# Will this change to a Trainium2 kernel pass its check?

The kernel runs 3 model parts in a row (gpt2xl, stablelm, starcoder3) on the 8 cores of one Trainium2 chip. It is written with Tile and Bass and kept as a source tree under src/, which a build step joins into one file. The check builds it, runs it in the instruction-level simulator with the race detector on, and compares the outputs with a reference. The source before the change passes.

## The change

~~~diff
--- a/src/common/consts.py
+++ b/src/common/consts.py
@@ -12,9 +12,6 @@
     g.affine_select(m.mask_kq, m.mask_kq, [[1, 128]], ALU.is_ge, NEVER, base=0, channel_multiplier=-1)
     g.memset(m.ones, 1.0)
     g.memset(m.minus_half, -0.5)
-    g.memset(m.V[:, :, :, 64:65], 1.0)
-    for t in m.KTr:
-        m.nc.vector.memset(t[64:65, :, :], 1.0)
 def rows(queue, stage, vector, at, n):
     full = n // 128
     queue.dma_start(stage[at:at + full, :], vector[0:full * 128].rearrange("(r c) -> r c", c=128))
--- a/src/gpt2xl/down.py
+++ b/src/gpt2xl/down.py
@@ -1,11 +1,18 @@
-from src.common import flip, gemm
+from src.common import flip
 from src.gpt2xl import config as c
 def run(m, s, b, banks):
+    nc, at, hid = m.nc, 128 * (b % 3), m.hid[b // 3]
     for n, (a, size) in enumerate(c.CHUNKS):
-        bank = banks[n]
-        ps = bank.f32[:, 0:size]
-        at = 128 * (b % 3)
-        pairs = [(m.hid[b // 3][0:c.frows(f), f, at:at + 128], m.wdn[0:c.frows(f), f, a:a + size]) for f in range(c.FT)]
-        mark = gemm.chain(m, s, ps, bank, pairs)
-        flip.copied(m, s, (m.dve, m.act)[n % 2], m.part[b][:, a:a + size], ps, mark, bank)
+        m.pe.wait(*banks[n].freed)
+        for f in range(6):
+            nc.tensor.matmul(banks[n].f32[:, 0:size], hid[:, f, at:at + 128], m.wdn[:, f, a:a + size], start=f == 0, stop=False)
+    marks = []
+    for n, (a, size) in enumerate(c.CHUNKS):
+        rows = slice(32 * n, 32 * n + 32)
+        marks.append(m.pe.tick(nc.tensor.matmul(banks[n].f32[:, 0:size], hid[rows, 6, at:at + 128], m.wdn6[rows, :], start=False, stop=True,
+                                                tile_position=(32 * n, 0))))
+        s.last(m.pe, banks[n].f32)
+    s.last(m.pe, hid, m.wdn, m.wdn6)
+    for n, (a, size) in enumerate(c.CHUNKS):
+        flip.copied(m, s, (m.dve, m.act)[n % 2], m.part[b][:, a:a + size], banks[n].f32[:, 0:size], marks[n], banks[n])
 
--- a/src/gpt2xl/front.py
+++ b/src/gpt2xl/front.py
@@ -1,38 +1,37 @@
 from src.common import consts
 from src.common.lines import section
 from src.gpt2xl import config as c
-from src.gpt2xl import loads, norm1, qkv, vectors
-ORDER = "C0 C1 T0 C2 V0 T1 V1 C3 T2 V2 Q00 C4 T3 Q01 C5 T4 K00 V3 K01 T5 V4 Q10 V5 Q11 K10 K11".split()
+from src.gpt2xl import loads, norm1, pads, qkv, vectors
+ORDER = "S0 S1 C0 T0 S2 C1 T1 S3 C2 T2 S4 C3 T3 V0 V1 V2 S5 C4 T4 Q00 Q01 C5 T5 K00 K01 V3 V4 V5 Q10 Q11 K10 K11".split()
 def run(m):
     with section(m, "front") as s:
-        x = [loads.x(m, s, b) for b in range(3)]
+        x = [loads.x(m, s, b) for b in range(c.BLOCKS)]
         m.pid = m.nc.sync.partition_id()
-        w = {"V": loads.heads(m, s, m.wv, "w_v")}
-        x.append(loads.x(m, s, 3))
-        w["Q"] = loads.heads(m, s, m.wq, "w_q")
-        x.append(loads.x(m, s, 4))
+        w = {n: loads.heads(m, s, t, "w_" + n.lower()) for n, t in (("V", m.wv), ("Q", m.wq))}
         stage, bv = vectors.of_heads(m, s)
-        centred, turned, xhat_free, used, cols = {}, {}, {}, 0, None
+        w["K"] = loads.heads(m, s, m.wk, "w_k")
+        g_a = consts.turned(m, s, m.stage1, m.cols1, 0, 26, m.bank[4])
+        scaled, centred, turned, xhat_free, used, cols = {}, {}, {}, {}, 0, None
         for step in ORDER:
             b = int(step[1])
-            if step[0] == "C":
-                centred[b] = norm1.centre(m, s, b, x[b], xhat_free.get(b - 3))
-                if b == 0:
-                    w["K"] = loads.heads(m, s, m.wk, "w_k")
-                    x.append(loads.x(m, s, 5))
+            if step[0] == "S":
+                scaled[b] = norm1.statistics(m, s, b, x[b], centred.get(b - 2))
+                if b == 5:
+                    pads.attention(m, s)
+            elif step[0] == "C":
+                centred[b] = norm1.centre(m, s, b, scaled[b], xhat_free.get(b - 3))
                 if b == 5:
                     vectors.rest(m, s)
                     loads.big(m, s, centred[5])
-                continue
-            if step[0] == "T":
-                turned[b], xhat_free[b] = norm1.turn(m, s, b, centred[b])
-                continue
-            bank, used = m.bank[4 + used % 4], used + 1
-            if step[0] == "V":
-                qkv.values(m, s, b, bank, w["V"], bv, *turned[b])
-                continue
-            cols = cols or consts.turned(m, s, m.stage1b, m.cols1, 26, 4, bank, stage)
-            ready = [mark for i in range(3) for mark in turned[3 * b + i]]
-            wt, dst, bias = (m.wq, m.QT, 26) if step[0] == "Q" else (m.wk, m.KTr, 28)
-            qkv.heads(m, s, wt, dst, bias, b, int(step[2]), bank, w[step[0]], cols, *ready)
+            elif step[0] == "T":
+                turned[b], xhat_free[b] = norm1.turn(m, s, b, centred[b], g_a)
+            else:
+                bank, used = m.bank[4 + used % 4], used + 1
+                if step[0] == "V":
+                    qkv.values(m, s, b, bank, w["V"], bv, *turned[b])
+                    continue
+                cols = cols or consts.turned(m, s, m.stage1b, m.cols1, 26, 4, bank, stage)
+                ready = [mark for i in range(3) for mark in turned[3 * b + i]]
+                wt, dst, bias = (m.wq, m.QT, 26) if step[0] == "Q" else (m.wk, m.KTr, 28)
+                qkv.heads(m, s, wt, dst, bias, b, int(step[2]), bank, w[step[0]], cols, *ready)
 
--- a/src/gpt2xl/loads.py
+++ b/src/gpt2xl/loads.py
@@ -7,8 +7,10 @@
     w = m.ins["gpt2xl_" + name]
     return m.stream.load(s, dst, tiled(dst[:, :, 0:192], w[:, bass.ds(m.pid * 192, 192)]) + tiled(dst[:, :, 192:256], w[:, 1536:1600]))
 def big(m, s, *x_read):
-    for dst, name in ((m.wup, "w_up"), (m.wdn, "w_down")):
-        m.stream.load(s, dst, tiled(dst, m.ins["gpt2xl_" + name]))
+    m.stream.load(s, m.wup, tiled(m.wup, m.ins["gpt2xl_w_up"]))
+    w = m.ins["gpt2xl_w_down"]
+    m.stream.load(s, m.wdn, tiled(m.wdn, w[0:768, :]))
+    m.stream.load(s, m.wdn6, [(m.wdn6[32 * n:32 * n + 32, :], w[768:800, 400 * n:400 * n + 400]) for n in range(4)])
     m.stream.load(s, m.wo, tiled(m.wo, m.ins["gpt2xl_w_o"]), *x_read)
 def owned(m, s):
     parts = []
--- a/src/gpt2xl/norm1.py
+++ b/src/gpt2xl/norm1.py
@@ -1,17 +1,18 @@
 from src.common import flip, norm
 from src.gpt2xl import config as c
-def centre(m, s, b, loaded, xhat_free):
-    x, mv, st = m.xt[b], m.mv[b % 2], m.st[b % 2]
-    mark = norm.scales(m, s, mv, c.EPS, norm.stats(m, s, x, c.CHUNKS, st, mv, (loaded,)))
-    return norm.centred(m, s, m.dve, m.xhat[b % 3], x, mv, mark, xhat_free)
+def statistics(m, s, b, loaded, mv_free):
+    mv = m.mv[b % 2]
+    return norm.scales(m, s, mv, c.EPS, norm.stats(m, s, m.xt[b], c.CHUNKS, m.st[b % 2], mv, (loaded, mv_free)))
+def centre(m, s, b, scaled, xhat_free):
+    return norm.centred(m, s, m.dve, m.xhat[b % 3], m.xt[b], m.mv[b % 2], scaled, xhat_free)
 def columns(m, gain, bias):
     return [lambda k, r, at=at: m.cols1[0:r, at + k:at + k + 1] for at in (gain, bias)]
-def turn(m, s, b, mark):
+def turn(m, s, b, mark, cols):
     banks = [m.bank[2 * (b % 2)], m.bank[2 * (b % 2) + 1]]
     tiles = [(128 * k, c.krows(k)) for k in range(c.KT)]
     ps = flip.transposes(m, s, m.xhat[b % 3], tiles, banks, 8, mark)
     gains, biases = columns(m, 0, 13)
     at = 128 * (b % 3)
     dst = lambda k: m.hT[b // 3][0:c.krows(k), k, at:at + 128]
-    return flip.scaled(m, s, ps, dst, gains, biases, first=m.act), ps[-1][1]
+    return flip.scaled(m, s, ps, dst, gains, biases, cols, first=m.act), ps[-1][1]
 
--- /dev/null
+++ b/src/gpt2xl/pads.py
@@ -0,0 +1,26 @@
+from src.gpt2xl import config as c
+def first(m):
+    for t in (m.wq, m.wk, m.wv, *m.hT):
+        m.nc.gpsimd.memset(t[64:128, 12, :], 0.0)
+def attention(m, s):
+    g = m.nc.gpsimd
+    m.pool.settle()
+    for t in (*m.QT, *m.KTr):
+        m.pool.tick(g.memset(t[64:128, :, :], 0.0))
+    m.pool.settle()
+    for t in m.KTr:
+        m.pool.tick(g.memset(t[64:65, :, :], 1.0))
+    m.pool.settle()
+    m.pool.tick(g.memset(m.V[:, :, :, 64:65], 1.0))
+    s.last(m.pool, m.V, *m.QT, *m.KTr)
+def later(m, s):
+    m.pool.settle()
+    for t in (m.wo, m.wup):
+        m.pool.tick(m.nc.gpsimd.memset(t[64:128, 12, :], 0.0))
+    s.last(m.pool, m.wo, m.wup)
+def repeated(m, s):
+    m.pool.settle()
+    src = m.wup[:, :, 768:800].unsqueeze(2).to_broadcast([128, c.KT, 4, 32])
+    m.pool.tick(m.nc.gpsimd.tensor_copy(m.wup6.rearrange("p k (g n) -> p k g n", g=4), src))
+    s.last(m.pool, m.wup, m.wup6)
+
--- a/src/gpt2xl/plan.py
+++ b/src/gpt2xl/plan.py
@@ -16,15 +16,17 @@
     m.xhat2 = p("xhat2", "F", 7680, [112, c.D])
     m.h2own = [p(f"h2own{h}", "F", 10880 + 1248 * h, [128, c.KT, 48]) for h in range(2)]
     m.part = [p(f"part{b}", "F", 3200 * b, [128, c.D]) for b in range(c.BLOCKS)]
-    m.QT = [p(f"QT{h}", "G", 3072 * h, [65, c.SLOTS, c.HALF]) for h in range(2)]
-    m.KTr = [p(f"KTr{h}", "G", 6144 + 3072 * h, [65, c.SLOTS, c.HALF]) for h in range(2)]
+    m.QT = [p(f"QT{h}", "G", 3072 * h, [128, c.SLOTS, c.HALF]) for h in range(2)]
+    m.KTr = [p(f"KTr{h}", "G", 6144 + 3072 * h, [128, c.SLOTS, c.HALF]) for h in range(2)]
     m.V = p("V", "G", 12288, [128, c.BLOCKS, c.SLOTS, 65])
     m.hid = [p(f"hid{h}", "G", 5376 * h, [128, c.FT, c.HALF]) for h in range(2)]
     m.y0 = p("y0own", "G", 10752, [112, c.D])
     m.xres = p("xres", "H", 0, [112, c.D], F32)
     m.wo = p("wo", "A", 0, [128, c.KT, c.D])
     m.wup = p("wup", "B", 0, [128, c.KT, c.FF])
-    m.wdn = p("wdn", "B", 20800, [128, c.FT, c.D])
+    m.wdn = p("wdn", "B", 20800, [128, 6, c.D])
+    m.wdn6 = p("wdn6", "B", 40000, [128, 400])
+    m.wup6 = p("wup6", "F", 13408, [128, c.KT, 128])
     m.xown = p("xown", "D", 0, [112, c.D])
     m.rowb = p("rowb", "D", 3200, [112, c.D])
     m.rowd = p("rowd", "G", 10752, [112, c.D])
@@ -36,5 +38,5 @@
     m.mx = p("mx", "K", 1760, [128, 3, 2], F32)
     m.negm = p("negm", "K", 2432, [128, c.SLOTS, c.BLOCKS])
     m.rinv = [p(f"rinv{i}", "K", at, [128, 3], F32) for i, at in enumerate((2496, 2240))]
-    m.bv = p("bv", "K", 2528, [1, 256])
+    m.bv = p("bv", "K", 2528, [128, 256])
 
--- a/src/gpt2xl/project.py
+++ b/src/gpt2xl/project.py
@@ -14,6 +14,8 @@
     return mark
 def turned(m, s, banks):
     nc, n = m.nc, 112
+    pad = m.pool.tick(nc.gpsimd.memset(m.mixT[64:128, 12, :], 0.0))
+    s.last(m.pool, m.mixT)
     flat = m.mixown.rearrange("p r f -> p (r f)")
     ps = flip.transposes(m, s, flat, [(128 * k, 128) for k in range(12)], banks, 8)
     last = banks[1].bf16[0:64, 4 * n:5 * n]
@@ -22,13 +24,13 @@
     a = flip.copied(m, s, m.dve, m.mixT[:, 0:8, :], banks[0].bf16[:, 0:8 * n].rearrange("p (k t) -> p k t", t=n), ps[0][1], banks[0])
     b = flip.copied(m, s, m.act, m.mixT[:, 8:12, :], banks[1].bf16[:, 0:4 * n].rearrange("p (k t) -> p k t", t=n), mark, banks[1])
     b = flip.copied(m, s, m.act, m.mixT[0:64, 12, :], last, mark, banks[1])
-    return a, b
+    return a, b, pad
 def multiply(m, s, ready, banks):
     nc = m.nc
     for n, (a, size) in enumerate(c.CHUNKS):
         bank = banks[n]
         ps = bank.f32[0:112, 0:size]
-        pairs = [(m.mixT[0:c.krows(k), k, :], m.wo[0:c.krows(k), k, a:a + size]) for k in range(c.KT)]
+        pairs = [(m.mixT[:, k, :], m.wo[:, k, a:a + size]) for k in range(c.KT)]
         m.dve.wait(gemm.chain(m, s, ps, bank, pairs, *ready))
         mark = m.dve.tick(nc.vector.tensor_tensor(m.xres[:, a:a + size], ps, m.xres[:, a:a + size], ALU.add))
         bank.freed = (mark,)
--- a/src/gpt2xl/qkv.py
+++ b/src/gpt2xl/qkv.py
@@ -7,8 +7,7 @@
     ps = bank.f32[:, 0:c.HALF]
     m.pe.wait(*ready, *bank.freed)
     for k in range(c.KT):
-        r = c.krows(k)
-        inst = nc.tensor.matmul(ps, w[0:r, k, 128 * mt:128 * mt + 128], m.hT[half][0:r, k, :], start=k == 0, stop=k == c.KT - 1)
+        inst = nc.tensor.matmul(ps, w[:, k, 128 * mt:128 * mt + 128], m.hT[half][:, k, :], start=k == 0, stop=k == c.KT - 1)
     mark = m.pe.tick(inst)
     col, t = m.cols1[:, bias + mt:bias + mt + 1], dst[half]
     m.act.wait(mark, *ready)
@@ -25,13 +24,12 @@
     ps = bank.f32[:, 0:256]
     m.pe.wait(*ready, *bank.freed)
     for k in range(c.KT):
-        r = c.krows(k)
-        nc.tensor.matmul(ps, m.hT[b // 3][0:r, k, 128 * (b % 3):128 * (b % 3) + 128], m.wv[0:r, k, :], start=k == 0, stop=False)
-    mark = m.pe.tick(nc.tensor.matmul(ps, m.ones[0:1, :], m.bv, start=False, stop=True))
-    m.dve.wait(mark)
-    d = m.dve.tick(nc.vector.tensor_copy(m.V[:, b, :, 0:64], ps.rearrange("p (s e) -> p s e", s=c.SLOTS)))
+        inst = nc.tensor.matmul(ps, m.hT[b // 3][:, k, 128 * (b % 3):128 * (b % 3) + 128], m.wv[:, k, :], start=k == 0, stop=k == c.KT - 1)
+    m.dve.wait(m.pe.tick(inst), *ready)
+    heads = lambda t: t.rearrange("p (s e) -> p s e", s=c.SLOTS)
+    d = m.dve.tick(nc.vector.tensor_tensor(m.V[:, b, :, 0:64], heads(ps), heads(m.bv), ALU.add))
     bank.freed = (d,)
-    s.last(m.pe, m.hT[b // 3], m.wv, m.ones, m.bv, bank.f32)
-    s.last(m.dve, bank.f32, m.V)
+    s.last(m.pe, m.hT[b // 3], m.wv, bank.f32)
+    s.last(m.dve, bank.f32, m.V, m.bv)
     return d
 
--- a/src/gpt2xl/scores.py
+++ b/src/gpt2xl/scores.py
@@ -17,7 +17,7 @@
         used += 1
         m.pe.wait(*ready, *bank.freed)
         last = kh == half
-        inst = nc.tensor.matmul(bank.f32[:, 0:n], m.QT[half][0:64, slot, 128 * i:128 * i + 128], m.KTr[kh][0:64, slot, 0:n], start=True, stop=not last)
+        inst = nc.tensor.matmul(bank.f32[:, 0:n], m.QT[half][:, slot, 128 * i:128 * i + 128], m.KTr[kh][:, slot, 0:n], start=True, stop=not last)
         if last:
             inst = nc.tensor.matmul(bank.f32[:, n - 128:n], m.ident, m.mask_qk, start=False, stop=True)
         m.dve.wait(m.pe.tick(inst))
--- a/src/gpt2xl/up.py
+++ b/src/gpt2xl/up.py
@@ -5,16 +5,17 @@
 def run(m, s, half, banks, after_first=None):
     nc = m.nc
     for f in range(c.FT):
-        r, bank = c.frows(f), banks[(c.FT * half + f) % len(banks)]
-        ps = bank.f32[0:r, 0:c.HALF]
-        pairs = [(m.wup[0:c.krows(k), k, 128 * f:128 * f + r], m.h2T[half][0:c.krows(k), :, k, :]) for k in range(c.KT)]
+        bank = banks[(c.FT * half + f) % len(banks)]
+        ps = bank.f32[:, 0:c.HALF]
+        w = m.wup[:, :, 128 * f:128 * f + 128] if f < 6 else m.wup6
+        pairs = [(w[:, k, :], m.h2T[half][:, :, k, :]) for k in range(c.KT)]
         read = gemm.chain(m, s, ps, bank, pairs)
         if after_first and not f:
             after_first(read)
         m.act.wait(read)
-        dst = m.hid[half][0:r, f, :].rearrange("p (b o a) -> p o b a", b=3, o=8)
+        dst = m.hid[half][:, f, :].rearrange("p (b o a) -> p o b a", b=3, o=8)
         mark = m.act.tick(nc.scalar.activation(dst, ps.rearrange("p (o b a) -> p o b a", o=8, b=3), ACT.Gelu_apprx_tanh,
-                                               bias=m.cols1[0:r, 56 + f:57 + f]))
+                                               bias=m.cols1[:, 56 + f:57 + f]))
         bank.freed = (mark,)
         s.last(m.act, bank.f32, m.hid[half], m.cols1)
     return read
--- a/src/gpt2xl/vectors.py
+++ b/src/gpt2xl/vectors.py
@@ -14,12 +14,14 @@
     i, pid = m.ins, m.nc.scalar.partition_id()
     stage = m.stream.load(s, m.stage1b, heads(m, 0, i["gpt2xl_b_q"], pid) + heads(m, 1, i["gpt2xl_b_k"], pid), by=m.act)
     v = i["gpt2xl_b_v"]
-    bv = m.stream.load(s, m.bv, [(m.bv[:, 0:192], v[bass.ds(pid * 192, 192)][None, :]), (m.bv[:, 192:256], v[1536:1600][None, :])], by=m.act)
+    wide = lambda ap: ap[None, :].partition_broadcast(128)
+    bv = m.stream.load(s, m.bv, [(m.bv[:, 0:192], wide(v[bass.ds(pid * 192, 192)])), (m.bv[:, 192:256], wide(v[1536:1600]))], by=m.act)
     return stage, bv
 def rest(m, s):
     i, parts = m.ins, []
     for name, at, n in (("g_m", 0, c.D), ("b_m", 13, c.D), ("b_up", 26, c.FF)):
         parts += row_parts(m.stage1c, i["gpt2xl_" + name], at, n)
+    parts[-1:] = [(m.stage1c[32:33, a:a + 32], i["gpt2xl_b_up"][768:800][None, :]) for a in range(0, 128, 32)]
     m.stream.load(s, m.stage1c, parts)
     parts = []
     for name, at, n in (("stablelm_g_m", 0, 2048), ("stablelm_b_m", 16, 2048), ("starcoder3_g_a", 32, 3072), ("starcoder3_b_a", 56, 3072)):
--- a/src/schedule.py
+++ b/src/schedule.py
@@ -1,7 +1,7 @@
 from src.common import consts
 from src.common.lines import section
 from src.common.stream import tiled
-from src.gpt2xl import attention, down, exchanges, finish, front, loads, norm2, project, up, vectors
+from src.gpt2xl import attention, down, exchanges, finish, front, loads, norm2, pads, project, up, vectors
 from src.gpt2xl import config as c1
 from src.stablelm import config as c2
 from src.stablelm import down as down2
@@ -25,7 +25,7 @@
     consts.pick(m, scratch[:, 0:128].rearrange("p (r a) -> p r a", r=8))
     constants3.pick8(m, scratch[0:64, 128:192].rearrange("p (r a) -> p r a", r=8))
     constants3.make(m)
-    consts.columns(m, m.stage1, m.cols1, 26, 0)
+    pads.first(m)
 def gpt2xl_attention(m):
     front.run(m)
     with section(m, "own") as s:
@@ -37,6 +37,7 @@
         s.last(m.pool, m.mixown, m.mix24)
         m.pool.settle()
         constants3.signed_sine(m, s)
+        pads.later(m, s)
         staged = consts.turned(m, s, m.stage1c, m.cols1, 30, 33, m.bank[6])
         consts.turned(m, s, m.stage2, m.cols2, 0, 80, m.bank[7])
         project.residual(m, s, staged, rows)
@@ -48,7 +49,9 @@
 def gpt2xl_middle(m):
     with section(m, "project") as s:
         rowd = loads.bias_down(m, s)
-        mark = project.multiply(m, s, project.turned(m, s, m.bank[0:2]), m.bank[2:6])
+        mixT = project.turned(m, s, m.bank[0:2])
+        pads.repeated(m, s)
+        mark = project.multiply(m, s, mixT, m.bank[2:6])
         ready = norm2.run(m, s, mark, m.bank[6:8] + m.bank[0:2])
         norm2.with_bias(m, s, (rowd,), ready)
     exchanges.gather_h2(m)
~~~

## Review

The change touches tile placement, padding memsets, the front order and the down projection. Which regions and offsets do the tiles of src/gpt2xl/plan.py occupy, before the change enlarges QT, KTr, bv and adds wdn6 and wup6?

~~~text
$ cat -n src/gpt2xl/plan.py | sed -n '1,39p'
1	from src.common.arena import F32
2	from src.gpt2xl import config as c
3	def place(m):
4	    p = m.arena.place
5	    m.hT = [p(f"hT{h}", "D", h * 9984, [128, c.KT, c.HALF]) for h in range(2)]
6	    m.h2T = [p(f"h2T{h}", "D", h * 9984, [128, 8, c.KT, 48]) for h in range(2)]
7	    m.recv = [p(f"recv{b}", "D", b * 3200, [128, c.D]) for b in range(c.BLOCKS)]
8	    m.wq, m.wk, m.wv = (p(f"w{n}", "E", 6656 * i, [128, c.KT, 256]) for i, n in enumerate("qkv"))
9	    m.xt = [p(f"xt{b}", "A", 3200 * b, [128, c.D]) for b in range(c.BLOCKS)]
10	    m.xhat = [p(f"centred{i}", "F", 3072 + 3200 * i, [128, c.D]) for i in range(3)]
11	    m.PT = [p(f"PT{i}", "F", 7680 + 4608 * i, [128, 6, c.HALF]) for i in range(2)]
12	    m.mix = [p(f"mix{h}", "F", 16896 + 1536 * h, [128, 3, 256]) for h in range(2)]
13	    m.mixown = p("mixown", "F", 0, [112, 8, 192])
14	    m.mix24 = p("mix24", "F", 3072, [112, 8, 64])
15	    m.mixT = p("mixT", "F", 4096, [128, c.KT, 112])
16	    m.xhat2 = p("xhat2", "F", 7680, [112, c.D])
17	    m.h2own = [p(f"h2own{h}", "F", 10880 + 1248 * h, [128, c.KT, 48]) for h in range(2)]
18	    m.part = [p(f"part{b}", "F", 3200 * b, [128, c.D]) for b in range(c.BLOCKS)]
19	    m.QT = [p(f"QT{h}", "G", 3072 * h, [65, c.SLOTS, c.HALF]) for h in range(2)]
20	    m.KTr = [p(f"KTr{h}", "G", 6144 + 3072 * h, [65, c.SLOTS, c.HALF]) for h in range(2)]
21	    m.V = p("V", "G", 12288, [128, c.BLOCKS, c.SLOTS, 65])
22	    m.hid = [p(f"hid{h}", "G", 5376 * h, [128, c.FT, c.HALF]) for h in range(2)]
23	    m.y0 = p("y0own", "G", 10752, [112, c.D])
24	    m.xres = p("xres", "H", 0, [112, c.D], F32)
25	    m.wo = p("wo", "A", 0, [128, c.KT, c.D])
26	    m.wup = p("wup", "B", 0, [128, c.KT, c.FF])
27	    m.wdn = p("wdn", "B", 20800, [128, c.FT, c.D])
28	    m.xown = p("xown", "D", 0, [112, c.D])
29	    m.rowb = p("rowb", "D", 3200, [112, c.D])
30	    m.rowd = p("rowd", "G", 10752, [112, c.D])
31	    m.stage1 = p("stage1", "H", 0, [26, 128])
32	    m.stage1b = p("stage1b", "H", 256, [4, 128])
33	    m.stage1c = p("stage1c", "H", 512, [33, 128])
34	    m.st = [p(f"st{i}", "K", at, [128, 4, 6], F32) for i, at in enumerate((2304, 2112))]
35	    m.mv = [p(f"mv{i}", "K", at, [128, 4], F32) for i, at in enumerate((2400, 2208))]
36	    m.mx = p("mx", "K", 1760, [128, 3, 2], F32)
37	    m.negm = p("negm", "K", 2432, [128, c.SLOTS, c.BLOCKS])
38	    m.rinv = [p(f"rinv{i}", "K", at, [128, 3], F32) for i, at in enumerate((2496, 2240))]
39	    m.bv = p("bv", "K", 2528, [1, 256])
~~~

The plan showed fixed byte placement. Hazards so far: QT, KTr and bv enlarged; wup6 at F 13408; wdn6 at B 40000; mv reuse; removed ones. The plan printed the tile offsets but not KT, FT, FF, SLOTS or CHUNKS. What values do KT, FT, FF, HALF, CHUNKS, krows and frows have in src/gpt2xl/config.py?

~~~text
$ cat -n src/gpt2xl/config.py | sed -n '1,13p'
1	T, D, HD, SLOTS = 768, 1600, 64, 4
2	BLOCKS, HALF = 6, 384
3	KT = 13
4	OWN = 16
5	EPS = 1e-5
6	FF = 800
7	FT = 7
8	CHUNKS = [(n * 400, 400) for n in range(4)]
9	HALVES = [(0, 48), (64, 112)]
10	def krows(k):
11	    return min(128, D - 128 * k)
12	def frows(f):
13	    return min(128, FF - 128 * f)
~~~

The change splits layer-norm statistics from centring, and mv reuse is among the hazards. In src/common/norm.py, which engines run stats, scales and centred, and which waits do they take?

~~~text
$ cat -n src/common/norm.py | sed -n '1,34p'
1	from concourse import mybir
2	ALU = mybir.AluOpType
3	ACT = mybir.ActivationFunctionType
4	def stats(m, s, src, chunks, st, mv, ready, again=0):
5	    nc, n = m.nc, len(chunks)
6	    m.dve.wait(*ready)
7	    for i, (a, size) in enumerate(chunks):
8	        mark = m.dve.tick(nc.vector.bn_stats(st[:, i, :], src[:, a:a + size]))
9	    return aggregate(m, s, st, mv, n, mark, again)
10	def aggregate(m, s, st, mv, n, mark, again=0):
11	    nc = m.nc
12	    m.dve.wait(mark)
13	    if again:
14	        m.dve.wait(m.dve.tick(nc.vector.tensor_copy(st[:, n:n + again, :], st[:, 0:again, :])))
15	    mark = m.dve.tick(nc.vector.bn_aggr(mv[:, 0:2], st[:, 0:n + again, :]))
16	    s.last(m.dve, st, mv)
17	    return mark
18	def scales(m, s, mv, eps, mark):
19	    g, n = m.nc.gpsimd, mv.shape[0]
20	    m.pool.wait(mark)
21	    m.pool.wait(m.pool.tick(g.tensor_scalar(mv[:, 1:2], mv[:, 1:2], eps, None, ALU.add)))
22	    m.pool.wait(m.pool.tick(g.tensor_tensor(mv[:, 2:3], mv[:, 1:2], m.minus_half[0:n, :], ALU.pow)))
23	    mark = m.pool.tick(g.tensor_scalar(mv[:, 3:4], mv[:, 0:1], mv[:, 2:3], -1.0, ALU.mult, ALU.mult))
24	    s.last(m.pool, mv, m.minus_half)
25	    return mark
26	def centred(m, s, line, out, src, mv, *ready):
27	    line.wait(*ready)
28	    if line is m.act:
29	        inst = m.nc.scalar.activation(out, src, ACT.Identity, bias=mv[:, 3:4], scale=mv[:, 2:3])
30	    else:
31	        inst = m.nc.vector.tensor_scalar(out, src, mv[:, 0:1], mv[:, 2:3], ALU.subtract, ALU.mult)
32	    mark = line.tick(inst)
33	    s.last(line, out, src, mv)
34	    return mark
~~~

Open hazards: QT row 64 read by widened scores, h2T rows 64 to 127 at k=12, F 13408, K 2528, tile_position. In src/gpt2xl/scores.py, when is QT row 64 written relative to its readers?

~~~text
$ cat -n src/gpt2xl/scores.py | sed -n '1,80p'
1	from concourse import mybir
2	from src.gpt2xl import config as c
3	ACT = mybir.ActivationFunctionType
4	ALU = mybir.AluOpType
5	AX = mybir.AxisListType
6	def pieces(half):
7	    out = []
8	    for i in range(3):
9	        if half:
10	            out.append((i, 0, c.HALF, 0))
11	        out.append((i, half, 128 * (i + 1), half))
12	    return out
13	def row_max(m, s, slot, half, banks, ready):
14	    nc, used = m.nc, 0
15	    for i, kh, n, col in pieces(half):
16	        bank = banks[used % len(banks)]
17	        used += 1
18	        m.pe.wait(*ready, *bank.freed)
19	        last = kh == half
20	        inst = nc.tensor.matmul(bank.f32[:, 0:n], m.QT[half][0:64, slot, 128 * i:128 * i + 128], m.KTr[kh][0:64, slot, 0:n], start=True, stop=not last)
21	        if last:
22	            inst = nc.tensor.matmul(bank.f32[:, n - 128:n], m.ident, m.mask_qk, start=False, stop=True)
23	        m.dve.wait(m.pe.tick(inst))
24	        out = m.mx[:, i, col:col + 1] if half else m.negm[:, slot, i:i + 1]
25	        mark = m.dve.tick(nc.vector.tensor_reduce(out, bank.f32[:, 0:n], AX.X, ALU.max, negate=not half))
26	        bank.freed = (mark,)
27	        s.last(m.pe, bank.f32, m.QT[half], m.KTr[kh], m.ident, m.mask_qk)
28	        s.last(m.dve, bank.f32, m.negm, m.mx)
29	    if half:
30	        m.dve.wait(mark)
31	        mark = m.dve.tick(nc.vector.tensor_reduce(m.negm[:, slot, 3:6], m.mx, AX.X, ALU.max, negate=True))
32	        s.last(m.dve, m.negm, m.mx)
33	    return mark
34	def max_row(m, s, slot, half, bank, ready):
35	    nc = m.nc
36	    ps = bank.bf16[0:1, 512:896]
37	    m.pe.wait(*ready, *bank.freed)
38	    for i in range(3):
39	        col = 3 * half + i
40	        inst = nc.tensor.transpose(ps[:, 128 * i:128 * i + 128], m.negm[:, slot, col:col + 1], m.ident)
41	    m.act.wait(m.pe.tick(inst))
42	    mark = m.act.tick(nc.scalar.copy(m.QT[half][64:65, slot, :], ps))
43	    bank.freed = (mark,)
44	    s.last(m.pe, bank.f32, m.negm, m.ident)
45	    s.last(m.act, bank.f32, m.QT[half])
46	    return mark
47	def probabilities(m, s, slot, half, PT, banks, row, free):
48	    nc, used = m.nc, 0
49	    m.act.wait(*free)
50	    for j in range(3 * half + 3):
51	        bank = banks[used % len(banks)]
52	        used += 1
53	        d = j - 3 * half
54	        lo = max(0, d) * 128
55	        m.pe.wait(row, *bank.freed)
56	        inst = nc.tensor.matmul(bank.f32[:, lo:c.HALF], m.KTr[j // 3][:, slot, 128 * (j % 3):128 * (j % 3) + 128],
57	                                m.QT[half][:, slot, lo:c.HALF], start=True, stop=d < 0)
58	        if d >= 0:
59	            inst = nc.tensor.matmul(bank.f32[:, lo:lo + 128], m.ident, m.mask_kq, start=False, stop=True)
60	        m.act.wait(m.pe.tick(inst))
61	        mark = m.act.tick(nc.scalar.activation(PT[:, j, lo:c.HALF], bank.f32[:, lo:c.HALF], ACT.Exp, scale=0.125))
62	        bank.freed = (mark,)
63	        s.last(m.pe, bank.f32, m.KTr[j // 3], m.QT[half], m.ident, m.mask_kq)
64	        s.last(m.act, bank.f32, PT)
65	    return mark
66	def mixed(m, s, slot, half, PT, bank, rinv, ready):
67	    nc = m.nc
68	    ps = bank.f32[:, 0:195].rearrange("p (i e) -> p i e", i=3)
69	    m.pe.wait(ready, *bank.freed)
70	    for i in range(3):
71	        b = 3 * half + i
72	        for j in range(b + 1):
73	            inst = nc.tensor.matmul(ps[:, i, :], PT[:, j, 128 * i:128 * i + 128], m.V[:, j, slot, :], start=j == 0, stop=j == b)
74	    pe = m.pe.tick(inst)
75	    m.dve.wait(pe)
76	    m.dve.wait(m.dve.tick(nc.vector.reciprocal(rinv, ps[:, :, 64])))
77	    mark = m.dve.tick(nc.vector.tensor_tensor(m.mix[half][:, :, 64 * slot:64 * slot + 64], ps[:, :, 0:64],
78	                                              rinv.unsqueeze(2).to_broadcast([128, 3, 64]), ALU.mult))
79	    bank.freed = (mark,)
80	    s.last(m.pe, PT, m.V, bank.f32)
~~~

The diff of up.py reads every partition of h2T at k=12, where the plan places h2T over hT in zone D. Which partitions of h2own at k=12 does src/gpt2xl/norm2.py write?

~~~text
$ cat -n src/gpt2xl/norm2.py | sed -n '1,28p'
1	from concourse import mybir
2	from src.common import flip, norm
3	from src.gpt2xl import config as c
4	from src.gpt2xl.norm1 import columns
5	ALU = mybir.AluOpType
6	CUT = 900
7	def run(m, s, stats_mark, banks):
8	    st, mv = m.st[0][0:112, :, :], m.mv[0][0:112, :]
9	    mark = norm.aggregate(m, s, st, mv, 4, stats_mark)
10	    mark = norm.scales(m, s, mv, c.EPS, mark)
11	    ready = [norm.centred(m, s, line, m.xhat2[:, a:b], m.xres[:, a:b], mv, mark)
12	             for line, a, b in ((m.dve, 0, CUT), (m.act, CUT, c.D))]
13	    m.pool.wait(mark)
14	    pad = [m.pool.tick(m.nc.gpsimd.memset(t[64:128, 12, :], 0.0)) for t in m.h2own]
15	    s.last(m.pool, *m.h2own)
16	    tiles = [(128 * k, c.krows(k)) for k in range(c.KT)]
17	    gains, biases = columns(m, 30, 43)
18	    for h, (lo, hi) in enumerate(c.HALVES):
19	        ps = flip.transposes(m, s, m.xhat2[lo:hi, :], tiles, banks[2 * h:2 * h + 2], 9, *ready)
20	        dst = lambda k, t=m.h2own[h]: t[0:c.krows(k), k, :]
21	        flip.scaled(m, s, ps, dst, gains, biases, *pad)
22	    return ready
23	def with_bias(m, s, loaded, ready):
24	    m.pool.settle()
25	    m.pool.wait(*loaded, *ready)
26	    mark = m.pool.tick(m.nc.gpsimd.tensor_tensor(m.xres, m.xres, m.rowd, ALU.add))
27	    s.last(m.pool, m.xres, m.rowd)
28	    return mark
~~~

The plan gave h2own at F 10880 as the source-shaped tile of h2T. Which partitions and k tiles does gather_h2 in src/gpt2xl/exchanges.py move into h2T?

~~~text
$ cat -n src/gpt2xl/exchanges.py | sed -n '1,25p'
1	from src.common import exchange
2	from src.gpt2xl import config as c
3	def scatter_mix(m, half):
4	    lo, hi = c.HALVES[half]
5	    with exchange.opened(m, [m.mixown, m.mix24], sems=2) as cc:
6	        exchange.scatter(m, cc, 0, m.mixown[lo:hi, :, :], m.mix[half][:, :, 0:192], "R (S a) i f -> S (i a) R f")
7	        exchange.scatter(m, cc, 1, m.mix24[lo:hi, :, :], m.mix[half][:, :, 192:256], "R (S a) i f -> S (i a) R f")
8	def gather_h2(m):
9	    with exchange.opened(m, m.h2T, sems=2) as cc:
10	        for h in range(2):
11	            exchange.gather(m, cc, h, m.h2T[h].rearrange("p r k t -> p r (k t)"), m.h2own[h].rearrange("p k t -> p (k t)"),
12	                            "R p f -> S p R f")
13	def scatter_part(m, b):
14	    with exchange.opened(m, [m.recv[b]]) as cc:
15	        exchange.scatter(m, cc, 0, m.recv[b], m.part[b], "R (S a) n -> S (R a) n")
16	def send_y0(m, half):
17	    lo, hi = c.HALVES[half]
18	    with exchange.opened(m, [m.y0all[half]], to_one=True) as cc:
19	        exchange.to_rank0(m, cc, 0, m.y0all[half], lambda rank: m.y0all[half][rank, :, :], m.y0[lo:hi, :])
20	    m.nc.sync.dma_start(m.y0all[half][0, :, :], m.y0[lo:hi, :])
21	def store_y0(m, half):
22	    for i in range(3):
23	        at = 384 * half + 128 * i
24	        m.nc.sync.dma_start(m.outs[0][at:at + 128, :].rearrange("(r a) n -> r a n", r=8), m.y0all[half][:, 16 * i:16 * i + 16, :],
25	                            cond=m.pid == 0)
~~~

The plan showed that place takes a zone letter and offset. Which placements in src/ share bytes with G 0 to 12288, K 2528 to 3040, F 13408 to 16736 and B 40000 to 40800?

~~~text
$ grep -rnE 'p\(f?"|place\(f?"|"[A-HK]", ' src
src/starcoder3/plan.py:5:    m.KT3 = p("KT3", "A", 24576, [128, c.PAIRS, c.NJ, 128])
src/starcoder3/plan.py:6:    m.Kn = p("Kn", "E", 0, [128, c.PAIRS, c.NJ, 128])
src/starcoder3/plan.py:7:    m.V3 = p("V3", "E", 0, [128, c.PAIRS, c.NJ, 128])
src/starcoder3/plan.py:8:    m.y0odd = p("y0odd", "B", 16896, [64, 1600])
src/starcoder3/plan.py:9:    m.w3 = p("w3", "B", 20800, [128, c.KT, 448])
src/starcoder3/plan.py:10:    m.wo3 = p("wo3", "C", 0, [128, c.KT, 384])
src/starcoder3/plan.py:11:    m.p16 = p("p16", "D", 0, [128, 2048])
src/starcoder3/plan.py:12:    m.p8 = p("p8", "D", 4096, [64, 2048])
src/starcoder3/plan.py:13:    m.x3 = p("x3", "D", 8192, [24, c.D])
src/starcoder3/plan.py:14:    m.xhat3 = p("xhat3", "D", 14336, [24, 2048])
src/starcoder3/plan.py:15:    m.y3 = p("y3", "D", 0, [24, 384])
src/starcoder3/plan.py:16:    m.x3own = p("x3own", "D", 1024, [24, 384])
src/starcoder3/plan.py:17:    m.mixc = p("mixc", "D", 18432, [128, 24, 24])
src/starcoder3/plan.py:18:    m.h3T = p("h3T", "G", 8192, [128, c.KT, 24])
src/starcoder3/plan.py:19:    m.q3 = p("q3", "B", 0, [24, 448], F32)
src/starcoder3/plan.py:20:    m.q72 = p("q72", "B", 1792, [72, 128], F32)
src/starcoder3/plan.py:21:    m.kn = p("kn", "B", 2304, [3, 256], F32)
src/starcoder3/plan.py:22:    m.vn = p("vn", "B", 3328, [3, 256], F32)
src/starcoder3/plan.py:23:    m.vnb = p("vnb", "B", 4352, [3, 256])
src/starcoder3/plan.py:24:    m.turn = [p(f"turn{i}", "B", 4864 + 512 * i, [72, 128], F32) for i in range(2)]
src/starcoder3/plan.py:25:    m.turn += [p(f"turn{i}", "D", i * 1024, [3, 256], F32) for i in (2, 3)]
src/starcoder3/plan.py:26:    m.qr = p("qr", "B", 5888, [72, 128])
src/starcoder3/plan.py:27:    m.kr = p("kr", "B", 6144, [3, 256])
src/starcoder3/plan.py:28:    m.qT3 = p("qT3", "B", 6656, [128, 72])
src/starcoder3/plan.py:29:    m.kT3 = p("kT3", "B", 6816, [128, 2, 3])
src/starcoder3/plan.py:30:    m.mx3 = [p(f"mx3{i}", "B", 6848 + 160 * i, [128, 72]) for i in range(3)]
src/starcoder3/plan.py:31:    m.snb = p("snb", "B", 7328, [3, 72])
src/starcoder3/plan.py:32:    m.diag = p("diag", "B", 7488, [72, 72])
src/starcoder3/plan.py:33:    m.neg72 = p("neg72", "B", 7648, [72, 1], F32)
src/starcoder3/plan.py:34:    m.bo3 = p("bo3", "B", 7680, [1, 384])
src/starcoder3/plan.py:35:    m.P3 = p("P3", "G", 0, [128, c.NJ, c.NS])
src/starcoder3/plan.py:36:    m.pnew = p("pnew", "G", 1600, [3, 72])
src/starcoder3/plan.py:37:    m.mixT3 = p("mixT3", "G", 1792, [128, 72])
src/starcoder3/plan.py:38:    m.rs = p("rs", "G", 1984, [128, 72], F32)
src/starcoder3/plan.py:39:    m.mixall = p("mixall", "G", 2304, [128, 8, 72])
src/starcoder3/plan.py:40:    m.b3 = p("b3", "F", 17792, [1, 448])
src/starcoder3/plan.py:41:    m.gained3 = p("gained3", "D", 4096, [128, c.KT, 24], F32)
src/starcoder3/plan.py:42:    m.mv3 = p("mv3", "K", 2272, [24, 4], F32)
src/starcoder3/plan.py:43:    m.cosb = p("cosb", "K", 3040, [72, 64])
src/starcoder3/plan.py:44:    m.sinb = p("sinb", "K", 3168, [72, 64])
(106 lines in all)
~~~

The scores file is the reader of QT and KTr. In which order does src/gpt2xl/attention.py call the maxima and the exponentials of each half?

~~~text
$ cat -n src/gpt2xl/attention.py | sed -n '1,25p'
1	from src.common.lines import section
2	from src.gpt2xl import config as c
3	from src.gpt2xl import scores
4	UNITS = [(h, s) for h in range(2) for s in range(c.SLOTS)]
5	def steps(m, s, first, last, state):
6	    maxes, probs, read = state
7	    for n in range(first, last):
8	        odd, even = m.bank[6 + n % 2], m.bank[6 + (n + 1) % 2]
9	        if n + 1 < len(UNITS):
10	            half, slot = UNITS[n + 1]
11	            maxes[n + 1] = scores.row_max(m, s, slot, half, m.bank[0:3], ())
12	        if 0 <= n < len(UNITS):
13	            half, slot = UNITS[n]
14	            row = scores.max_row(m, s, slot, half, odd, (maxes[n],))
15	        if 0 <= n - 1 < len(UNITS):
16	            ph, ps = UNITS[n - 1]
17	            _, read[n - 1] = scores.mixed(m, s, ps, ph, m.PT[(n - 1) % 2], even, m.rinv[n % 2], probs[n - 1])
18	        if 0 <= n < len(UNITS):
19	            probs[n] = scores.probabilities(m, s, slot, half, m.PT[n % 2], m.bank[3:6], row, (read.get(n - 2),))
20	def run_a(m, state):
21	    with section(m, "attend_a") as s:
22	        steps(m, s, -1, 5, state)
23	def run_b(m, state):
24	    with section(m, "attend_b") as s:
25	        steps(m, s, 5, len(UNITS) + 1, state)
~~~

The diff adds tile_position=(32 * n, 0) to the last matmul of each chunk. Which pages define tile_position and the tiles of the PE array that it selects?

~~~text
$ grep -rnE 'tile_position|row.?til|row group|quadrant|PE tile' docs
(library or docs, not printed)
~~~

V3 to V5 are written by the vector engine while the pool memset of column 64 is unordered with them, by the diff of qkv.py and pads.py. Which granularity does the race detector use?

~~~text
$ grep -rnE 'race detect|race_detect|RaceDetect|data race|overlap.*(byte|interval|strid)' docs
(library or docs, not printed)
~~~

The docs grep pointed to docs/trainium-docs/engines/01-tensor-engine.md lines 385 to 456, with a reorder window and a rule on row tiles that share a bank. Which order do row tiles keep against full matmuls, and may their increments come out of order?

~~~text
$ cat -n docs/trainium-docs/engines/01-tensor-engine.md | sed -n '383,445p'
(library or docs, not printed)
~~~

The docs grep pointed to docs/trainium-docs/programming-models/02-tile.md lines 154 and 171, on aliases and row tiles in a body. What does Tile order at a body's edges?

~~~text
$ cat -n docs/trainium-docs/programming-models/02-tile.md | sed -n '140,182p'
(library or docs, not printed)
~~~

The tensor engine page's line 405 reports, from traces, matmuls that started and ended in program order, and line 433 asks for a bank per row tile; by 02-tile.md, Tile orders accesses to aliases outside a body and at the edges of one with done=. The shape from partition_broadcast and the detector's granularity both stay open. Does the check confirm that the changed kernel passes?

## Verdict

1. The change pads short operands to 128 rows, splits layer-norm statistics from centring, and runs the last down rows as four row tiles.
2. mv and st: S2 to S5 follow C0 to C3 in ORDER and wait for centred[b-2]; closed.
3. QT row 64: pads.attention zeroes it. attention.py lines 9 to 14 issue row_max before max_row for each unit, and scores.py line 41 makes the copy wait for a later PE tick; closed.
4. Padding at k=12: wq, wk, wv and hT in first; wo and wup in later; mixT through pad; h2own by norm2.py line 14, gathered whole; closed.
5. Bytes: wup6 spans F 13408 to 16736, between h2own's end at 13376 and mix at 16896. Among gpt2xl's placements it shares bytes with PT1, part4 and part5, used in other sections; by 02-tile.md line 154, Tile orders accesses to such aliases at the edges of bodies with done=, where alloc_sbuf_tensor_at placed them under different names. bv ends at K 3040, where cosb starts. wdn6 lies inside the old wdn.
6. Down: the row tiles use four banks, and 01-tensor-engine.md line 405 reports from traces that matmuls ended in program order, so the marks likely hold. A full matmul before a row tile in one bank is open, likely ordered by shared rows.
7. V3 to V5 beside the unordered pool memset of V column 64 weighs most: the bytes are disjoint, but the detector's granularity was not read. It likely passes. The shape from partition_broadcast is also open, likely accepted. gemm.py was not read.

Forecast: passes.

## The check

~~~text
tile_stack_gpt2xl_stablelm_starcoder3.py: 42 modules, 1387 lines
Relative error of output 0 in the simulator: 3.959e-03
Relative error of output 1 in the simulator: 5.571e-03
Relative error of output 2 in the simulator: 6.178e-03
1 passed
~~~

## What the pass rests on

The check answered that the changed kernel passes, with relative errors of 3.959e-03, 5.571e-03 and 6.178e-03. A break must remove one guard. Does src/gpt2xl/project.py have any wait besides pad between the pool memset of mixT and the PE read in multiply?

~~~text
$ cat -n src/gpt2xl/project.py | sed -n '1,42p'
1	from concourse import mybir
2	from src.common import flip, gemm
3	from src.gpt2xl import config as c
4	ALU = mybir.AluOpType
5	def residual(m, s, free, loaded):
6	    g = m.nc.gpsimd
7	    m.pool.settle()
8	    m.pool.wait(free)
9	    m.pool.wait(m.pool.tick(g.memset(m.xres[32:64, :], 0.0)), *loaded)
10	    for lo, hi in c.HALVES:
11	        m.pool.settle()
12	        mark = m.pool.tick(g.tensor_tensor(m.xres[lo:hi, :], m.xown[lo:hi, :], m.rowb[lo:hi, :], ALU.add))
13	    s.last(m.pool, m.xres, m.xown, m.rowb)
14	    return mark
15	def turned(m, s, banks):
16	    nc, n = m.nc, 112
17	    pad = m.pool.tick(nc.gpsimd.memset(m.mixT[64:128, 12, :], 0.0))
18	    s.last(m.pool, m.mixT)
19	    flat = m.mixown.rearrange("p r f -> p (r f)")
20	    ps = flip.transposes(m, s, flat, [(128 * k, 128) for k in range(12)], banks, 8)
21	    last = banks[1].bf16[0:64, 4 * n:5 * n]
22	    mark = m.pe.tick(nc.tensor.transpose(last, m.mix24[:, 0, :], m.ident[0:n, 0:n]))
23	    s.last(m.pe, m.mix24, banks[1].f32)
24	    a = flip.copied(m, s, m.dve, m.mixT[:, 0:8, :], banks[0].bf16[:, 0:8 * n].rearrange("p (k t) -> p k t", t=n), ps[0][1], banks[0])
25	    b = flip.copied(m, s, m.act, m.mixT[:, 8:12, :], banks[1].bf16[:, 0:4 * n].rearrange("p (k t) -> p k t", t=n), mark, banks[1])
26	    b = flip.copied(m, s, m.act, m.mixT[0:64, 12, :], last, mark, banks[1])
27	    return a, b, pad
28	def multiply(m, s, ready, banks):
29	    nc = m.nc
30	    for n, (a, size) in enumerate(c.CHUNKS):
31	        bank = banks[n]
32	        ps = bank.f32[0:112, 0:size]
33	        pairs = [(m.mixT[:, k, :], m.wo[:, k, a:a + size]) for k in range(c.KT)]
34	        m.dve.wait(gemm.chain(m, s, ps, bank, pairs, *ready))
35	        mark = m.dve.tick(nc.vector.tensor_tensor(m.xres[:, a:a + size], ps, m.xres[:, a:a + size], ALU.add))
36	        bank.freed = (mark,)
37	        s.last(m.dve, bank.f32)
38	        m.dve.wait(mark)
39	        mark = m.dve.tick(nc.vector.bn_stats(m.st[0][0:112, n, :], m.xres[:, a:a + size]))
40	    s.last(m.dve, m.xres, m.st[0])
41	    return mark
~~~

The diff passes ready, which holds a, b and pad, into gemm.chain, a file not read so far. Which marks does the PE take in src/common/gemm.py before its first matmul, and which tensors does it list?

~~~text
$ cat -n src/common/gemm.py | sed -n '1,12p'
1	def chain(m, s, out, bank, pairs, *ready, before=None):
2	    m.pe.wait(*ready, *bank.freed)
3	    n = len(pairs)
4	    for k, (lhsT, rhs) in enumerate(pairs):
5	        inst = m.nc.tensor.matmul(out, lhsT, rhs, start=k == 0, stop=k == n - 1)
6	    mark = m.pe.tick(inst)
7	    seen = set()
8	    for t in (bank.f32, *(t for pair in pairs for t in pair)):
9	        if t.tensor.name not in seen:
10	            seen.add(t.tensor.name)
11	            s.last(m.pe, t)
12	    return mark
~~~

Project.py lines 17 to 27 and gemm.py line 2 showed the pool memset reach PE in these two files through the pad mark, since a and b come from DVE and ACT copies that do not wait for the pool. Does the race detector report the widened read once pad leaves the returned marks?

The changed multiply reads all 128 rows of mixT at k=12, and the pool memset in project.turned zeroes rows 64 to 127. The pad mark makes PE wait for that memset through gemm.chain. Marks a and b stand for copies by DVE and ACT that wait for PE transposes, which take no pool mark in these lines. Without pad the memset and the PE read are unordered, so the race detector should raise RaceCondition, even if the memset happens to finish first.

~~~diff
--- a/src/gpt2xl/project.py
+++ b/src/gpt2xl/project.py
@@ -24,7 +24,7 @@
     a = flip.copied(m, s, m.dve, m.mixT[:, 0:8, :], banks[0].bf16[:, 0:8 * n].rearrange("p (k t) -> p k t", t=n), ps[0][1], banks[0])
     b = flip.copied(m, s, m.act, m.mixT[:, 8:12, :], banks[1].bf16[:, 0:4 * n].rearrange("p (k t) -> p k t", t=n), mark, banks[1])
     b = flip.copied(m, s, m.act, m.mixT[0:64, 12, :], last, mark, banks[1])
-    return a, b, pad
+    return a, b
 def multiply(m, s, ready, banks):
     nc = m.nc
     for n, (a, size) in enumerate(c.CHUNKS):
~~~

The build should pass, and the simulator should stop with a RaceCondition between the Pool memset of mixT rows 64 to 127 in project.turned and a PE matmul read of mixT in project.multiply.

~~~text
tile_stack_gpt2xl_stablelm_starcoder3.py: 42 modules, 1387 lines
E   concourse.bass_interp.WorkerRaceCondition: Worker process crashed during simulation: 1 (exit code 1), 2 (exit code 1), 3 (exit code 1), 4 (exit code 1), 5 (exit code 1), 6 (exit code 1), 7 (exit code 1), 8 (exit code 1)
E   Worker 1 raised bass_rust.RaceCondition: Single-core race (core 0)
E   READ(timed_kernel/mixT_131) without proper synchronization with prior op WRITE(timed_kernel/mixT_131) which is Pool instruction #60, but this READ is only synchronized with Pool instructions through #58.
E   Prior Instruction I-1560 :  PL Memset wait:S[line_pool]>=34 out=[dt.bfloat16@timed_kernel/mixT_131_set+94528:[[1456, 64], [1, 112]]] mode=Const constant=0  update:S[line_pool]++1 layer=timed_kernel
E   Current Instruction I-1595 :  PE Matmult out=[dt.float32@bank2_set:[[512, 112], [1, 400]]] in=[dt.bfloat16@timed_kernel/wo_150_set+19200:[[20800, 128], [1, 400]], dt.bfloat16@timed_kernel/mixT_131_set+1344:[[1456, 128], [1, 112]]] start_tensor_calc=False stop_tensor_calc=True tile_size=(128, 128) tile_position=(0, 0)  update:S[line_pe]++1 layer=timed_kernel
E   Prior WRITE AP: PhysicalAccessPattern(ap=[[1456, 64], [1, 112]], offset=94528, dtype=dt.bfloat16, dynamic_ap_info=None, memref='timed_kernel/mixT_131', memsetref='timed_kernel/mixT_131_set', shape_register=None, bass_ap=None)
E   Current READ AP: PhysicalAccessPattern(ap=[[1456, 128], [1, 112]], offset=1344, dtype=dt.bfloat16, dynamic_ap_info=None, memref='timed_kernel/mixT_131', memsetref='timed_kernel/mixT_131_set', shape_register=None, bass_ap=None)
E   Shadow view of prior WRITE:765
E   Shadow view of current READ:832
E   Prior Instruction Traceback:
E     File "test_sim_stack_gpt2xl_stablelm_starcoder3.py", line 1161, in test_tile_stack_gpt2xl_stablelm_starcoder3
E       _rtest()
E     File "test_sim_stack_gpt2xl_stablelm_starcoder3.py", line 867, in test_tile_stack_gpt2xl_stablelm_starcoder3
E       _ret = tile_stack_gpt2xl_stablelm_starcoder3_kernel(tc, ins, outs)
E     File "src/main.py:30, in tile_stack_gpt2xl_stablelm_starcoder3_kernel
E       schedule__run(m)
E     File "src/schedule.py:136, in schedule__run
E       schedule__gpt2xl_middle(m)
E     File "src/schedule.py:52, in schedule__gpt2xl_middle
E       mixT = gpt2xl_project__turned(m, s, m.bank[0:2])
E     File "src/gpt2xl/project.py:17, in gpt2xl_project__turned
E       pad = m.pool.tick(nc.gpsimd.memset(m.mixT[64:128, 12, :], 0.0))
E   Current Instruction Traceback:
E     File "test_sim_stack_gpt2xl_stablelm_starcoder3.py", line 1161, in test_tile_stack_gpt2xl_stablelm_starcoder3
E       _rtest()
E     File "test_sim_stack_gpt2xl_stablelm_starcoder3.py", line 867, in test_tile_stack_gpt2xl_stablelm_starcoder3
E       _ret = tile_stack_gpt2xl_stablelm_starcoder3_kernel(tc, ins, outs)
E     File "src/main.py:30, in tile_stack_gpt2xl_stablelm_starcoder3_kernel
E       schedule__run(m)
E     File "src/schedule.py:136, in schedule__run
E       schedule__gpt2xl_middle(m)
E     File "src/schedule.py:54, in schedule__gpt2xl_middle
E       mark = gpt2xl_project__multiply(m, s, mixT, m.bank[2:6])
E     File "src/gpt2xl/project.py:34, in gpt2xl_project__multiply
E       m.dve.wait(common_gemm__chain(m, s, ps, bank, pairs, *ready))
E     File "src/common/gemm.py:5, in common_gemm__chain
E       inst = m.nc.tensor.matmul(out, lhsT, rhs, start=k == 0, stop=k == n - 1)
E   caused by RuntimeError: in instruction I-1595: OpDebugInfo(OpDebugInfoData { op_name: None, tensorizer_id: None, filename: Some("tile_stack_gpt2xl_stablelm_starcoder3.py"), lineno: Some(389), bass_funcname: Some("common_gemm__chain"), kernel_name: Some("test_tile_stack_gpt2xl_stablelm_starcoder3:timed_kernel"), 
E   (The other workers' errors are in this exception's `raised`, and on stderr.)
1 failed
~~~

## Why

The changed project.multiply reads all 128 rows of mixT at k=12, where the old code read krows(12) = 64. In src/gpt2xl/project.py, project.turned zeroes rows 64 to 127 with a Pool memset, and its mark pad, a count of line_pool, reaches PE through ready in gemm.chain. With pad the check passed. With pad alone left out of the return, worker 1 raised RaceCondition: the PE matmul read mixT synchronized with Pool through instruction #58, while the memset was #60. That run isolates this one wait; the other parts of the change, such as the row tiles in down.run, were not isolated. In these versions, multiply's read of mixT held where ready covered each engine that wrote the rows read in project.turned, and failed where Pool's mark was missing.

Read before the verdict: src/gpt2xl/plan.py:1-39, src/gpt2xl/config.py:1-13, src/common/norm.py:1-34, src/gpt2xl/scores.py:1-80, src/gpt2xl/norm2.py:1-28, src/gpt2xl/exchanges.py:1-25, src/gpt2xl/attention.py:1-25, docs/trainium-docs/engines/01-tensor-engine.md:383-445, docs/trainium-docs/programming-models/02-tile.md:140-182.
